# Will this change to a Trainium2 kernel pass its check?

The kernel runs 3 model parts in a row (ditl, mixerb, mamba370) on the 8 cores of one Trainium2 chip. It is written with Tile and Bass and kept as a source tree under src/, which a build step joins into one file. The check builds it, runs it in the instruction-level simulator with the race detector on, and compares the outputs with a reference. The source before the change passes.

## The change

~~~diff
--- a/src/common/memory_map.py
+++ b/src/common/memory_map.py
@@ -76,15 +76,15 @@
     _x = _put(f"x{_i}", [128, 1024], BF16, "boot", "norm1", at=110_208 if _i == 0 else None)
 _put("xh", [128, 4, 1024], BF16, "norm1", "norm1")
 _put("hT", [128, 8, 512], BF16, "norm1", "qkv")
-WORK = _put("qz_b", [128, 2, 256], BF16, "boot", "attn") - 1024
-_put("qz_a", [128, 2, 256], BF16, "boot", "attn")
+WORK = BUFFERS["hT"][0] + 8192
+for _n in ("b0", "b1", "a0", "a1"):
+    _put("qz_" + _n, [128, 256], BF16, "boot", "attn")
 for _n in "01":
     _put("kz_" + _n, [128, 512], BF16, "boot", "attn")
 _put("val", [128, 4, 2, 66], BF16, "boot", "attn")
 for _i in range(2):
     _put(f"probT_{_i}", [128, 4, 256], BF16, "attn", "attn")
-for _i in range(2):
-    _put(f"mix_{_i}", [128, 128], BF16, "attn", "attn")
+_put("mixed", [128, 2, 128], BF16, "attn", "attn")
 _at["next"] = WORK + 11_776
 _put("xo", [64, 1024], BF16, "boot", "norm1")
 _put("xoT", [128, 8, 64], F32, "norm1", "proj")
--- a/src/ditl/attention.py
+++ b/src/ditl/attention.py
@@ -1,11 +1,11 @@
 from concourse import mybir
 from src.ditl import mod, own, qkv
 from src.ditl.config import HALF, ROW_AT
-ALU, ACTF = mybir.AluOpType, mybir.ActivationFunctionType
+ALU, ACTF, BF16 = mybir.AluOpType, mybir.ActivationFunctionType, mybir.dt.bfloat16
 X = mybir.AxisListType.X
 UNITS = [(qt, head) for half in (1, 0) for head in (0, 1) for qt in (2 * half, 2 * half + 1)]
 S_BANKS, ST_BANKS, O_BANKS = (0, 1, 2), (3, 4, 5), (6, 7)
-TURN_AT = 256
+TURN_AT = 512
 def attend(prog):
     sb, pe, act, dve = prog.sb, prog.pe, prog.act, prog.dve
     with prog.section("attention") as sec:
@@ -18,18 +18,17 @@
         a.exponentials(0)
         a.rows(1)
         v.append(qkv.values(prog, sec, 2))
-        first = qkv.copy_values(prog, 0, v[1])
+        qkv.copy_values(prog, 0, v[1])
         a.exponentials(1)
         v.append(qkv.values(prog, sec, 3))
         a.ready = qkv.copy_values(prog, 1, v[3])
-        rest = mod.rest(prog, sec, first)
-        a.values(0, rest)
+        a.exped[2] = mod.rest(prog, sec, a.exped[2])
+        a.values(0)
         a.values(1)
         a.scale("b")
-        a.scores(4, 5)
+        a.lent = own.turn(prog, sec, a.filled[1])
         a.turn("b")
-        a.lent = own.turn(prog, sec, a.filled[1])
-        a.scores(6, 7)
+        a.scores(4, 5, 6, 7)
         for group in (2, 3):
             a.rows(group)
             a.exponentials(group)
@@ -37,16 +36,17 @@
             a.values(group)
         a.scale("a")
         a.turn("a")
-        sec.hold(pe, sb("qz_b"), sb("qz_a"), *prog.both("kz"), sb("val"), sb("ident"), sb("neg_max"), *prog.both("probT"), *prog.both("mix"))
-        sec.hold(act, sb("qz_b"), sb("qz_a"), *prog.both("probT"), *prog.banks.pairs)
-        sec.hold(dve, sb("stat2"), sb("neg_max"), sb("val"), *prog.both("mix"), *prog.banks.pairs)
+        queries = [a.queries(g) for g in range(4)]
+        sec.hold(pe, *queries, *prog.both("kz"), sb("val"), sb("ident"), sb("neg_max"), *prog.both("probT"), sb("mixed"))
+        sec.hold(act, *queries, *prog.both("probT"), *prog.banks.pairs)
+        sec.hold(dve, sb("stat2"), sb("neg_max"), sb("val"), sb("mixed"), *prog.banks.pairs)
 class Attention:
     def __init__(self, prog, sec):
         self.prog, self.sec = prog, sec
-        self.max, self.filled, self.exped, self.valued, self.scaled, self.sent = {}, {}, {}, {}, {}, {}
+        self.max, self.filled, self.exped, self.valued = {}, {}, {}, {}
         self.tiles = 0
     def queries(self, group):
-        return self.prog.sb("qz_b" if group < 2 else "qz_a")[:, group % 2, :]
+        return self.prog.sb(f"qz_{'ba'[group // 2]}{group % 2}")
     def scores(self, *units):
         prog, nc, sb, pe, dve = self.prog, self.prog.nc, self.prog.sb, self.prog.pe, self.prog.dve
         for u in units:
@@ -75,36 +75,34 @@
             pe.after(self.exped.get(n - 3))
             for i in range(2):
                 kt = 2 * pair + i
-                inst = nc.tensor.matmul(out[:, i * HALF : (i + 1) * HALF], sb(f"kz_{head}")[:, kt * 128 : (kt + 1) * 128], self.queries(group),
+                inst = nc.tensor.matmul(out[:, i * HALF : (i + 1) * HALF], sb(f"kz_{head}")[:, kt * 128 : (kt + 1) * 128], self.queries(group)[:],
                                         start=True, stop=True)
             act.after(pe.up(inst), self.valued.get(group - 2))
             self.exped[n] = act.up(nc.scalar.activation(prob[:, 2 * pair : 2 * pair + 2, :].rearrange("p k q -> p (k q)"), out, ACTF.Exp))
-    def values(self, group, *free):
+    def values(self, group):
         prog, nc, sb, pe, head = self.prog, self.prog.nc, self.prog.sb, self.prog.pe, group % 2
         prob = sb(f"probT_{head}")
-        pe.after(self.exped[2 * group + 1], self.ready, *free)
+        pe.after(self.exped[2 * group + 1], self.ready, self.sent if group == 2 else None)
         for i in range(2):
-            pe.after(self.sent.get(i) if group == 2 else None)
             out = prog.banks.f32(O_BANKS[i])[:, head * 66 : head * 66 + 65]
             for kt in range(4):
                 inst = nc.tensor.matmul(out, prob[:, kt, i * 128 : (i + 1) * 128], sb("val")[:, kt, head, 0:65], start=kt == 0, stop=kt == 3)
         self.valued[group] = pe.up(inst)
     def scale(self, half):
         prog, nc, sb, dve = self.prog, self.prog.nc, self.prog.sb, self.prog.dve
+        out = prog.banks.wide(O_BANKS[0] // 2, 132).rearrange("p b (h e) -> p b h e", h=2)
+        inv = sb("stat2")[:].rearrange("p (b h) -> p b h", b=2)
         dve.after(self.valued[1 if half == "b" else 3])
-        for i in range(2):
-            out = prog.banks.f32(O_BANKS[i])[:, 0:132].rearrange("p (h e) -> p h e", h=2)
-            inv = sb("stat2")[:, 2 * i : 2 * i + 2]
-            dve.after(dve.up(nc.vector.reciprocal(inv, out[:, :, 64])))
-            self.scaled[i] = dve.up(nc.vector.tensor_tensor(sb(f"mix_{i}")[:].rearrange("p (h e) -> p h e", h=2), out[:, :, 0:64],
-                                                            inv.unsqueeze(2).to_broadcast([128, 2, 64]), ALU.mult))
+        dve.after(dve.up(nc.vector.reciprocal(inv, out[:, :, :, 64])))
+        self.scaled = dve.up(nc.vector.tensor_tensor(sb("mixed")[:].rearrange("p b (h e) -> p b h e", h=2), out[:, :, :, 0:64],
+                                                     inv.unsqueeze(3).to_broadcast([128, 2, 2, 64]), ALU.mult))
     def turn(self, half):
         prog, nc, sb, pe, dve = self.prog, self.prog.nc, self.prog.sb, self.prog.pe, self.prog.dve
-        dest = sb("mixT_" + half)
+        dest, out = sb("mixT_" + half), prog.banks.pair(O_BANKS[0] // 2)[:].bitcast(BF16).rearrange("p (b c) -> p b c", b=2)[:, :, TURN_AT : TURN_AT + 128]
+        pe.after(self.scaled)
         for i in range(2):
-            out = prog.banks.b16(O_BANKS[i])[:, 2 * TURN_AT : 2 * TURN_AT + 128]
-            pe.after(self.scaled[i])
-            dve.after(pe.up(nc.tensor.transpose(out, sb(f"mix_{i}")[:], sb("ident")[:])))
-            self.sent[i] = dve.up(nc.vector.tensor_copy(dest[:, 4 * i : 4 * i + 4, :].rearrange("p r t -> p (r t)"), out))
-        self.sec.free(self.sent[1], dest)
+            inst = nc.tensor.transpose(out[:, i, :], sb("mixed")[:, i, :], sb("ident")[:])
+        dve.after(pe.up(inst))
+        self.sent = dve.up(nc.vector.tensor_copy(dest[:].rearrange("p (b r) t -> p b (r t)", b=2), out))
+        self.sec.free(self.sent, dest)
 
--- a/src/ditl/mod.py
+++ b/src/ditl/mod.py
@@ -2,7 +2,7 @@
 from src.common import idle
 ALU, X = mybir.AluOpType, mybir.AxisListType.X
 BANK, COND_BANK = 6, 4
-REST_BANK = 6
+REST_BANK = 5
 FIRST = {"a": 0, "b": 16}
 def project(prog, sec):
     nc, sb, pe, act = prog.nc, prog.sb, prog.pe, prog.act
--- a/src/ditl/qkv.py
+++ b/src/ditl/qkv.py
@@ -44,22 +44,16 @@
     kz, col, eighth = prog.both("kz"), sb("col_a"), sb("b_q8")
     act.after(act.up(nc.scalar.activation(eighth[:], col[:, B_Q : B_Q + 1], ACTF.Copy, scale=QK_SCALE)), ready)
     dve.after(ready)
-    def query(half, head):
-        rows, cols = HEADS[head], slice(HALF, 2 * HALF) if half == "b" else slice(0, HALF)
-        return act.up(nc.scalar.activation(sb("qz_" + half)[rows, head, :], q[rows, cols], ACTF.Identity, bias=eighth[rows, :], scale=QK_SCALE))
-    low, high = HEADS
-    sec.free(act.up(nc.scalar.activation(kz[0][low, :], k[low, :], ACTF.Identity, bias=col[low, B_K : B_K + 1])), kz[0])
-    m_q = dve.up(nc.vector.tensor_scalar(sb("qz_b")[low, 0, :], q[low, HALF:], col[low, B_Q : B_Q + 1], QK_SCALE, ALU.add, ALU.mult))
-    sec.free(m_q, sb("qz_b"))
-    m_k = dve.up(nc.vector.tensor_scalar(kz[1][high, :], k[high, :], col[high, B_K : B_K + 1], None, ALU.add))
-    sec.free(m_k, kz[1])
-    sec.free(query("b", 1), sb("qz_b"))
+    for head, rows in enumerate(HEADS):
+        sec.free(act.up(nc.scalar.activation(kz[head][rows, :], k[rows, :], ACTF.Identity, bias=col[rows, B_K : B_K + 1])), kz[head])
+        qz = sb(f"qz_b{head}")
+        m_q = dve.up(nc.vector.tensor_scalar(qz[rows, :], q[rows, HALF:], col[rows, B_Q : B_Q + 1], QK_SCALE, ALU.add, ALU.mult))
+        sec.free(m_q, qz)
     act.after(m_q)
-    query("a", 0)
-    m = query("a", 1)
-    sec.free(m, sb("qz_a"))
-    sec.hold(dve, prog.banks.pair(K_BANK // 2), col, sb("mod"))
-    sec.hold(act, prog.banks.pair(Q_BANK // 2), prog.banks.pair(K_BANK // 2), eighth, sb("mod"), col)
+    for head, rows in enumerate(HEADS):
+        qz = sb(f"qz_a{head}")
+        sec.free(act.up(nc.scalar.activation(qz[rows, :], q[rows, 0:HALF], ACTF.Identity, bias=eighth[rows, :], scale=QK_SCALE)), qz)
+    sec.hold(act, prog.banks.pair(Q_BANK // 2), eighth, sb("mod"), col)
 def values(prog, sec, j):
     nc, sb, pe = prog.nc, prog.sb, prog.pe
     hT, out = sb("hT"), prog.banks.f32(V_BANKS[j // 2])[:, j % 2 * 128 : (j % 2 + 1) * 128]
@@ -78,9 +72,9 @@
     with prog.section("frame") as sec:
         for head, rows in enumerate(reversed(HEADS)):
             for half in "ba":
-                nc.gpsimd.memset(sb("qz_" + half)[rows, head, :], 0.0)
+                nc.gpsimd.memset(sb(f"qz_{half}{head}")[rows, :], 0.0)
             pool.after(pool.up(nc.gpsimd.memset(kz[head][rows, :], 0.0)))
             nc.gpsimd.memset(kz[head][rows.start : rows.start + 1, :], 1.0)
         m = pool.up(nc.gpsimd.memset(val[:, :, :, 64:65], 1.0))
-        sec.free(m, sb("qz_b"), sb("qz_a"), *kz, val)
+        sec.free(m, *kz, val, *(sb(f"qz_{half}{head}") for half in "ba" for head in (0, 1)))
 
~~~

## Review

The change rewrites the attention tile layout, the rest bank in src/ditl/mod.py and the holds in src/ditl/qkv.py. What do lines 1 to 80 of src/ditl/attention.py hold before the change?

~~~text
$ cat -n src/ditl/attention.py | sed -n '1,80p'
1	from concourse import mybir
2	from src.ditl import mod, own, qkv
3	from src.ditl.config import HALF, ROW_AT
4	ALU, ACTF = mybir.AluOpType, mybir.ActivationFunctionType
5	X = mybir.AxisListType.X
6	UNITS = [(qt, head) for half in (1, 0) for head in (0, 1) for qt in (2 * half, 2 * half + 1)]
7	S_BANKS, ST_BANKS, O_BANKS = (0, 1, 2), (3, 4, 5), (6, 7)
8	TURN_AT = 256
9	def attend(prog):
10	    sb, pe, act, dve = prog.sb, prog.pe, prog.act, prog.dve
11	    with prog.section("attention") as sec:
12	        a = Attention(prog, sec)
13	        a.scores(0, 1, 2)
14	        v = [qkv.values(prog, sec, 0)]
15	        a.scores(3)
16	        a.rows(0)
17	        v.append(qkv.values(prog, sec, 1))
18	        a.exponentials(0)
19	        a.rows(1)
20	        v.append(qkv.values(prog, sec, 2))
21	        first = qkv.copy_values(prog, 0, v[1])
22	        a.exponentials(1)
23	        v.append(qkv.values(prog, sec, 3))
24	        a.ready = qkv.copy_values(prog, 1, v[3])
25	        rest = mod.rest(prog, sec, first)
26	        a.values(0, rest)
27	        a.values(1)
28	        a.scale("b")
29	        a.scores(4, 5)
30	        a.turn("b")
31	        a.lent = own.turn(prog, sec, a.filled[1])
32	        a.scores(6, 7)
33	        for group in (2, 3):
34	            a.rows(group)
35	            a.exponentials(group)
36	        for group in (2, 3):
37	            a.values(group)
38	        a.scale("a")
39	        a.turn("a")
40	        sec.hold(pe, sb("qz_b"), sb("qz_a"), *prog.both("kz"), sb("val"), sb("ident"), sb("neg_max"), *prog.both("probT"), *prog.both("mix"))
41	        sec.hold(act, sb("qz_b"), sb("qz_a"), *prog.both("probT"), *prog.banks.pairs)
42	        sec.hold(dve, sb("stat2"), sb("neg_max"), sb("val"), *prog.both("mix"), *prog.banks.pairs)
43	class Attention:
44	    def __init__(self, prog, sec):
45	        self.prog, self.sec = prog, sec
46	        self.max, self.filled, self.exped, self.valued, self.scaled, self.sent = {}, {}, {}, {}, {}, {}
47	        self.tiles = 0
48	    def queries(self, group):
49	        return self.prog.sb("qz_b" if group < 2 else "qz_a")[:, group % 2, :]
50	    def scores(self, *units):
51	        prog, nc, sb, pe, dve = self.prog, self.prog.nc, self.prog.sb, self.prog.pe, self.prog.dve
52	        for u in units:
53	            (qt, head), out = UNITS[u], prog.banks.f32(S_BANKS[u % 3])
54	            pe.after(self.max.get(u - 3), self.filled.get((u - 3) // 2), self.lent if u == 6 else None)
55	            m = pe.up(nc.tensor.matmul(out, self.queries(u // 2)[:, qt % 2 * 128 : (qt % 2 + 1) * 128], sb(f"kz_{head}")[:], start=True, stop=True))
56	            dve.after(m)
57	            self.max[u] = dve.up(nc.vector.tensor_reduce(sb("neg_max")[:, u : u + 1], out, X, ALU.max, negate=True))
58	    def rows(self, group):
59	        prog, nc, sb, pe, act = self.prog, self.prog.nc, self.prog.sb, self.prog.pe, self.prog.act
60	        at, bank = ROW_AT[group % 2], prog.banks.f32(S_BANKS[(2 * group + 1) % 3])
61	        pe.after(self.max[2 * group + 1])
62	        for i in range(2):
63	            u = 2 * group + i
64	            inst = nc.tensor.matmul(bank[at : at + 1, i * 128 : (i + 1) * 128], sb("neg_max")[:, u : u + 1], sb("ident")[:], start=True, stop=True)
65	        act.after(pe.up(inst))
66	        self.filled[group] = act.up(nc.scalar.copy(self.queries(group)[at : at + 1, :], bank[at : at + 1, 0:HALF]))
67	    def exponentials(self, group):
68	        prog, nc, sb, pe, act, head = self.prog, self.prog.nc, self.prog.sb, self.prog.pe, self.prog.act, group % 2
69	        prob = sb(f"probT_{head}")
70	        pe.after(self.filled[group])
71	        for pair in range(2):
72	            n = self.tiles
73	            self.tiles += 1
74	            out = prog.banks.f32(ST_BANKS[n % 3])
75	            pe.after(self.exped.get(n - 3))
76	            for i in range(2):
77	                kt = 2 * pair + i
78	                inst = nc.tensor.matmul(out[:, i * HALF : (i + 1) * HALF], sb(f"kz_{head}")[:, kt * 128 : (kt + 1) * 128], self.queries(group),
79	                                        start=True, stop=True)
80	            act.after(pe.up(inst), self.valued.get(group - 2))
~~~

Those lines showed scores, rows and exponentials in S_BANKS 0 to 2 and ST_BANKS 3 to 5, O_BANKS 6 and 7. What does the rest projection in src/ditl/mod.py write, wait for and hold, given that REST_BANK moves from 6 to 5?

~~~text
$ cat -n src/ditl/mod.py | sed -n '1,80p'
1	from concourse import mybir
2	from src.common import idle
3	ALU, X = mybir.AluOpType, mybir.AxisListType.X
4	BANK, COND_BANK = 6, 4
5	REST_BANK = 6
6	FIRST = {"a": 0, "b": 16}
7	def project(prog, sec):
8	    nc, sb, pe, act = prog.nc, prog.sb, prog.pe, prog.act
9	    w, cond, mine, ps = sb("w_mod_a"), sb("cond"), sb("mod_mine_a"), prog.banks.f32(BANK)
10	    idle.table(prog, "silu")
11	    row, col = sb("cond_in"), prog.banks.f32(COND_BANK)[:, 0:1]
12	    m = pe.up(nc.tensor.matmul(col, row[:], sb("ones_row")[0:1, 0:1], start=True, stop=True))
13	    sec.free(m, row, sb("ones_row"))
14	    act.after(m)
15	    m = act.up(nc.scalar.activation(cond[:], col, mybir.ActivationFunctionType.Silu))
16	    sec.free(m, prog.banks.pair(COND_BANK // 2))
17	    pe.after(m)
18	    for g in range(mine.shape[1]):
19	        inst = nc.tensor.matmul(ps[:, g : g + 1], w[:, g * 128 : (g + 1) * 128], cond[:], start=True, stop=True)
20	    m = pe.up(inst)
21	    sec.free(m, w, cond)
22	    act.after(m)
23	    m = act.up(nc.scalar.copy(mine[:], ps[:, 0 : mine.shape[1]]))
24	    sec.free(m, mine, prog.banks.pair(BANK // 2))
25	    idle.table(prog, "exp")
26	def rest(prog, sec, free):
27	    nc, sb = prog.nc, prog.sb
28	    prog.pe.after(free)
29	    w, cond, mine, ps = sb("w_mod_b"), sb("cond"), sb("mod_mine_b"), prog.banks.f32(REST_BANK)
30	    for g in range(mine.shape[1]):
31	        inst = nc.tensor.matmul(ps[:, g : g + 1], w[:, g * 128 : (g + 1) * 128], cond[:], start=True, stop=True)
32	    m = prog.pe.up(inst)
33	    sec.free(m, w, cond)
34	    prog.act.after(m)
35	    m = prog.act.up(nc.scalar.copy(mine[:], ps[:, 0 : mine.shape[1]]))
36	    sec.free(m, mine)
37	    return m
38	def add_up(prog, sec, part):
39	    nc, sb, dve = prog.nc, prog.sb, prog.dve
40	    every, first = sb("mod_all_" + part), FIRST[part]
41	    out = sb("mod")[:, first : first + every.shape[2]]
42	    dve.after(dve.up(nc.vector.tensor_reduce(out, every[:].rearrange("p r g -> p g r"), X, ALU.add)))
43	    m = dve.up(nc.vector.tensor_tensor(out, out, sb("col_m")[:, first : first + every.shape[2]], ALU.add))
44	    sec.free(m, every, sb("col_m"), sb("mod"))
45	    return m
46	def first(prog):
47	    with prog.section("mod_a") as sec:
48	        project(prog, sec)
49	def add_rest(prog):
50	    with prog.section("mod_sum") as sec:
51	        add_up(prog, sec, "b")
52	def add_ones(prog):
53	    nc, col, pool = prog.nc, prog.sb("col_m"), prog.pool
54	    with prog.section("mod_ones") as sec:
55	        for c in (1, 4):
56	            m = pool.up(nc.gpsimd.tensor_scalar(col[:, 8 * c : 8 * c + 8], col[:, 8 * c : 8 * c + 8], 1.0, None, ALU.add))
57	        sec.free(m, col)
58	def view(prog):
59	    return prog.sb("mod")[:].rearrange("p (c t) -> p c t", c=6)
~~~

What do the queries, keys and values of src/ditl/qkv.py write and wait for, and which banks do they hold?

~~~text
$ cat -n src/ditl/qkv.py | sed -n '1,80p'
1	from concourse import mybir
2	from src.common import idle
3	from src.ditl.mod import add_up, view
4	from src.ditl.config import B_K, B_Q, FT, HALF, QK_SCALE, SCALE1, SHIFT1
5	ALU, ACTF = mybir.AluOpType, mybir.ActivationFunctionType
6	Q_BANK, K_BANK, V_BANKS = 4, 5, (6, 7)
7	WARM_BANK = 7
8	ON_ACT = (2, 3, 7)
9	HEADS = (slice(0, 64), slice(64, 128))
10	def project(prog):
11	    nc, sb, banks = prog.nc, prog.sb, prog.banks
12	    pe, act, dve = prog.pe, prog.act, prog.dve
13	    hT, mod, col = sb("hT"), view(prog), sb("col_a")
14	    with prog.section("qkv") as sec:
15	        ready = add_up(prog, sec, "a")
16	        act.after(ready)
17	        dve.after(ready)
18	        made = []
19	        for ft in range(FT):
20	            src = banks.b16(ft // 2)[:, ft % 2 * 512 : (ft % 2 + 1) * 512]
21	            scale, shift = mod[:, SCALE1, ft : ft + 1], mod[:, SHIFT1, ft : ft + 1]
22	            if ft in ON_ACT:
23	                act.after(made[6] if ft == 7 else None)
24	                made.append(act.up(nc.scalar.activation(hT[:, ft, :], src, ACTF.Identity, bias=shift, scale=scale)))
25	            else:
26	                made.append(dve.up(nc.vector.tensor_scalar(hT[:, ft, :], src, scale, shift, ALU.mult, ALU.add)))
27	        sec.free(made[3], banks.pair(0))
28	        sec.free(made[1], banks.pair(0))
29	        sec.free(made[7], banks.pair(1))
30	        sec.free(made[5], banks.pair(1))
31	        idle.keep_warm(prog, sec, WARM_BANK, 2)
32	        q, k = banks.f32(Q_BANK), banks.f32(K_BANK)
33	        for ft in range(FT):
34	            pe.after(made[ft])
35	            nc.tensor.matmul(k, sb("w_k")[:, ft, :], hT[:, ft, :], start=ft == 0, stop=ft == FT - 1)
36	            inst = nc.tensor.matmul(q, sb("w_q")[:, ft, :], hT[:, ft, :], start=ft == 0, stop=ft == FT - 1)
37	        mq = pe.up(inst)
38	        sec.free(mq, sb("w_q"), sb("w_k"))
39	        for made_last in (made[6], made[7]):
40	            sec.free(made_last, hT)
41	        place(prog, sec, q, k, mq)
42	def place(prog, sec, q, k, ready):
43	    nc, sb, act, dve = prog.nc, prog.sb, prog.act, prog.dve
44	    kz, col, eighth = prog.both("kz"), sb("col_a"), sb("b_q8")
45	    act.after(act.up(nc.scalar.activation(eighth[:], col[:, B_Q : B_Q + 1], ACTF.Copy, scale=QK_SCALE)), ready)
46	    dve.after(ready)
47	    def query(half, head):
48	        rows, cols = HEADS[head], slice(HALF, 2 * HALF) if half == "b" else slice(0, HALF)
49	        return act.up(nc.scalar.activation(sb("qz_" + half)[rows, head, :], q[rows, cols], ACTF.Identity, bias=eighth[rows, :], scale=QK_SCALE))
50	    low, high = HEADS
51	    sec.free(act.up(nc.scalar.activation(kz[0][low, :], k[low, :], ACTF.Identity, bias=col[low, B_K : B_K + 1])), kz[0])
52	    m_q = dve.up(nc.vector.tensor_scalar(sb("qz_b")[low, 0, :], q[low, HALF:], col[low, B_Q : B_Q + 1], QK_SCALE, ALU.add, ALU.mult))
53	    sec.free(m_q, sb("qz_b"))
54	    m_k = dve.up(nc.vector.tensor_scalar(kz[1][high, :], k[high, :], col[high, B_K : B_K + 1], None, ALU.add))
55	    sec.free(m_k, kz[1])
56	    sec.free(query("b", 1), sb("qz_b"))
57	    act.after(m_q)
58	    query("a", 0)
59	    m = query("a", 1)
60	    sec.free(m, sb("qz_a"))
61	    sec.hold(dve, prog.banks.pair(K_BANK // 2), col, sb("mod"))
62	    sec.hold(act, prog.banks.pair(Q_BANK // 2), prog.banks.pair(K_BANK // 2), eighth, sb("mod"), col)
63	def values(prog, sec, j):
64	    nc, sb, pe = prog.nc, prog.sb, prog.pe
65	    hT, out = sb("hT"), prog.banks.f32(V_BANKS[j // 2])[:, j % 2 * 128 : (j % 2 + 1) * 128]
66	    nc.tensor.matmul(out, sb("ones_row")[0:1, 0:128], sb("b_v")[:], start=True, stop=False)
67	    for ft in range(FT):
68	        inst = nc.tensor.matmul(out, hT[:, ft, j * 128 : (j + 1) * 128], sb("w_v")[:, ft, :], start=False, stop=ft == FT - 1)
69	    m = pe.up(inst)
70	    sec.free(m, hT, sb("w_v"), sb("b_v"), sb("ones_row"))
71	    return m
72	def copy_values(prog, i, ready):
73	    dst, src = prog.sb("val")[:, 2 * i : 2 * i + 2, :, 0:64], prog.banks.f32(V_BANKS[i])[:, 0:256].rearrange("p (j h e) -> p j h e", j=2, h=2)
74	    prog.dve.after(ready)
75	    return prog.dve.up(prog.nc.vector.tensor_copy(dst, src))
76	def frame(prog):
77	    nc, sb, pool, kz, val = prog.nc, prog.sb, prog.pool, prog.both("kz"), prog.sb("val")
78	    with prog.section("frame") as sec:
79	        for head, rows in enumerate(reversed(HEADS)):
80	            for half in "ba":
~~~

The four new query tiles take 4 times 512 bytes and mixed takes 512 bytes, equal to the old sizes, so WORK and later offsets stay. Hazards to settle: PSUM bank 5 shared by rest and k or ST scores, bank pair 3 shared by values and transposes, lost releases of banks, and wait counts. Where are the methods up, after, free, hold and section defined, which set how waits and releases are counted?

~~~text
$ grep -rnE 'def |^class ' src/common
src/common/idle.py:2:def table(prog, name):
src/common/idle.py:4:def keep_warm(prog, sec, bank, n):
src/common/arena.py:4:def _bytes(shape, dtype):
src/common/arena.py:9:def check_plan():
src/common/arena.py:16:class Arena:
src/common/arena.py:17:    def __init__(self, nc):
src/common/arena.py:26:    def __getitem__(self, name):
src/common/banks.py:4:class Banks:
src/common/banks.py:5:    def __init__(self, nc):
src/common/banks.py:7:    def pair(self, i):
src/common/banks.py:9:    def f32(self, bank):
src/common/banks.py:11:    def b16(self, bank):
src/common/banks.py:13:    def wide(self, i, cols):
src/common/stream.py:2:class Queue:
src/common/stream.py:3:    def __init__(self, tc, name, engine):
src/common/stream.py:8:class Stream:
src/common/stream.py:9:    def __init__(self, prog):
src/common/stream.py:13:    def run(self, name, loads, queue="sp", after=None):
src/common/lanes.py:2:class Lane:
src/common/lanes.py:3:    def __init__(self, tc, name, engine):
src/common/lanes.py:6:    def up(self, inst):
src/common/lanes.py:10:    def after(self, *marks):
src/common/lanes.py:14:class Section:
src/common/lanes.py:15:    def __init__(self, prog, name):
src/common/lanes.py:17:    def __enter__(self):
src/common/lanes.py:23:    def free(self, mark, *tensors):
src/common/lanes.py:25:    def hold(self, lane, *tensors):
src/common/lanes.py:27:    def loaded(self, sem, count, *tensors):
src/common/lanes.py:29:    def __exit__(self, kind, value, trace):
src/common/lanes.py:37:def make_lanes(tc):
src/common/mlp.py:4:def up_gelu(prog, sec, w, tiles, hid, bias, banks, scale):
src/common/mlp.py:14:def gelu_scaled(prog, outs, done, factor, pre, hid, bias):
src/common/mlp.py:22:def down_parts(prog, sec, w, hid, parts, made, groups, free=(), midway=None):
src/common/mlp.py:48:def rows_of(w):
src/common/mlp.py:50:def add_up(prog, sec, out, parts, begun=False):
src/common/memory_map.py:12:def _put(name, shape, dtype, born, dies, at=None):
src/common/consts.py:5:def first(prog):
src/common/consts.py:23:def later(prog):
src/common/consts.py:32:def columns(prog, name, bank):
src/common/consts.py:35:def turn_columns(prog, sec, name, bank):
(74 lines in all)
~~~

How does src/common/lanes.py count, order and release, and what do marks mean when several are passed or None?

~~~text
$ cat -n src/common/lanes.py | sed -n '1,60p'
1	ENGINES = ("pe", "act", "dve", "pool")
2	class Lane:
3	    def __init__(self, tc, name, engine):
4	        self.name, self.eng, self.n = name, engine, 0
5	        self.sem = tc.alloc_semaphore("lane_" + name)
6	    def up(self, inst):
7	        inst.then_inc(self.sem, 1)
8	        self.n += 1
9	        return (self, self.n)
10	    def after(self, *marks):
11	        for m in marks:
12	            if m is not None:
13	                self.eng.wait_ge(m[0].sem, m[1])
14	class Section:
15	    def __init__(self, prog, name):
16	        self.prog, self.name, self.done, self.held = prog, name, {}, []
17	    def __enter__(self):
18	        for lane in self.prog.lanes:
19	            lane.n = 0
20	        self.guard = self.prog.tc.tile_critical(name=self.name, done=self.done)
21	        self.guard.__enter__()
22	        return self
23	    def free(self, mark, *tensors):
24	        self.done.setdefault((mark[0].sem, mark[1]), []).extend(t[:] for t in tensors)
25	    def hold(self, lane, *tensors):
26	        self.held.append((lane, tensors))
27	    def loaded(self, sem, count, *tensors):
28	        self.done.setdefault((sem, count), []).extend(t[:] for t in tensors)
29	    def __exit__(self, kind, value, trace):
30	        if kind is None:
31	            for lane, tensors in [h for h in self.held if h[0].n]:
32	                self.free((lane, lane.n), *tensors)
33	            for lane in self.prog.lanes:
34	                if lane.n:
35	                    self.done.setdefault((lane.sem, lane.n), [])
36	        return self.guard.__exit__(kind, value, trace)
37	def make_lanes(tc):
38	    nc = tc.nc
39	    return [Lane(tc, n, e) for n, e in zip(ENGINES, (nc.tensor, nc.scalar, nc.vector, nc.gpsimd))]
~~~

Each mark is a lane and a count; done maps pairs of a semaphore and a count to tensors, and holds use the final lane count. How do b16 and wide in src/common/banks.py form their views, and does the changed bitcast of a whole pair match them?

~~~text
$ cat -n src/common/banks.py | sed -n '1,20p'
1	from concourse import mybir
2	F32, BF16 = mybir.dt.float32, mybir.dt.bfloat16
3	WORDS = 512
4	class Banks:
5	    def __init__(self, nc):
6	        self.pairs = [nc.alloc_psum_tensor(f"pair{i}", [128, 2 * WORDS], F32) for i in range(4)]
7	    def pair(self, i):
8	        return self.pairs[i]
9	    def f32(self, bank):
10	        return self.pairs[bank // 2][:, bank % 2 * WORDS : (bank % 2 + 1) * WORDS]
11	    def b16(self, bank):
12	        return self.f32(bank).bitcast(BF16)
13	    def wide(self, i, cols):
14	        return self.pairs[i][:].rearrange("p (b c) -> p b c", b=2)[:, :, :cols]
~~~

Banks are views of four tensor pairs. Which lines of src/ditl/attention.py follow line 80, where values, scale and turn lie?

~~~text
$ cat -n src/ditl/attention.py | sed -n '80,112p'
80	            act.after(pe.up(inst), self.valued.get(group - 2))
81	            self.exped[n] = act.up(nc.scalar.activation(prob[:, 2 * pair : 2 * pair + 2, :].rearrange("p k q -> p (k q)"), out, ACTF.Exp))
82	    def values(self, group, *free):
83	        prog, nc, sb, pe, head = self.prog, self.prog.nc, self.prog.sb, self.prog.pe, group % 2
84	        prob = sb(f"probT_{head}")
85	        pe.after(self.exped[2 * group + 1], self.ready, *free)
86	        for i in range(2):
87	            pe.after(self.sent.get(i) if group == 2 else None)
88	            out = prog.banks.f32(O_BANKS[i])[:, head * 66 : head * 66 + 65]
89	            for kt in range(4):
90	                inst = nc.tensor.matmul(out, prob[:, kt, i * 128 : (i + 1) * 128], sb("val")[:, kt, head, 0:65], start=kt == 0, stop=kt == 3)
91	        self.valued[group] = pe.up(inst)
92	    def scale(self, half):
93	        prog, nc, sb, dve = self.prog, self.prog.nc, self.prog.sb, self.prog.dve
94	        dve.after(self.valued[1 if half == "b" else 3])
95	        for i in range(2):
96	            out = prog.banks.f32(O_BANKS[i])[:, 0:132].rearrange("p (h e) -> p h e", h=2)
97	            inv = sb("stat2")[:, 2 * i : 2 * i + 2]
98	            dve.after(dve.up(nc.vector.reciprocal(inv, out[:, :, 64])))
99	            self.scaled[i] = dve.up(nc.vector.tensor_tensor(sb(f"mix_{i}")[:].rearrange("p (h e) -> p h e", h=2), out[:, :, 0:64],
100	                                                            inv.unsqueeze(2).to_broadcast([128, 2, 64]), ALU.mult))
101	    def turn(self, half):
102	        prog, nc, sb, pe, dve = self.prog, self.prog.nc, self.prog.sb, self.prog.pe, self.prog.dve
103	        dest = sb("mixT_" + half)
104	        for i in range(2):
105	            out = prog.banks.b16(O_BANKS[i])[:, 2 * TURN_AT : 2 * TURN_AT + 128]
106	            pe.after(self.scaled[i])
107	            dve.after(pe.up(nc.tensor.transpose(out, sb(f"mix_{i}")[:], sb("ident")[:])))
108	            self.sent[i] = dve.up(nc.vector.tensor_copy(dest[:, 4 * i : 4 * i + 4, :].rearrange("p r t -> p (r t)"), out))
109	        self.sec.free(self.sent[1], dest)
~~~

Line 61 of src/ditl/qkv.py loses the DVE hold of pair 2, col_a and mod. What do the docs say of tile_critical?

~~~text
$ grep -rnE 'tile_critical|done=|bank bound|cross.*bank|span.*bank|free dim|dimensions|same bank' docs
(library or docs, not printed)
~~~

The docs grep pointed to docs/trainium-docs/programming-models/02-tile.md, lines 118 to 160, for critical sections. Views with three free dimensions already occur, in copy_values. Does a tile listed under one lane's final count count as finished even if another lane's accesses are unlisted, as after the loss of the DVE hold?

~~~text
$ cat -n docs/trainium-docs/programming-models/02-tile.md | sed -n '116,166p'
(library or docs, not printed)
~~~

Lines 147 to 157 showed, for a section with done=, that a tile counts as finished when all its keys are reached, that Tile holds a body instruction back until the preceding accesses to its tensors are done, and that an increment of a listed semaphore waits for the previous section's count. What do the docs say of PSUM accesses by Vector and Scalar that cross a 2 KiB bank, or of two engines on one bank?

~~~text
$ grep -rnE '(PSUM|psum).*(bank|2 ?Ki?B).*(both|two|one|cross|span|adjacent|multiple|same)|multi-bank|several banks|[34]D|AP.*(max|at most|up to).*dim' docs/trainium-docs
(library or docs, not printed)
~~~

The docs grep pointed to docs/trainium-docs/memories/01-sbuf.md line 64, on reads crossing PSUM rows. Does that rule admit the bf16 copy in turn and the float32 reads in scale over banks 6 and 7?

~~~text
$ cat -n docs/trainium-docs/memories/01-sbuf.md | sed -n '37,82p'
(library or docs, not printed)
~~~

How does docs/trainium-docs/memories/02-psum.md, around lines 189 to 215, define a conflict, and does it count two readers of one bank?

~~~text
$ cat -n docs/trainium-docs/memories/02-psum.md | sed -n '160,215p'
(library or docs, not printed)
~~~

The documents showed that float32 PSUM steps across 2 KiB rows were measured on Vector and Scalar, the bf16 form not stated, and that unordered accesses by two engines, two reads included, to one bank and quadrant conflict. The bf16 copy over banks 6 and 7 stays open by the page, but those lines name no simulator refusal of it.

## Verdict

1. Bytes: four 512-byte qz tiles replace two of 1024, and mixed (512) replaces two of 256, so offsets and WORK stay.
2. Bank 5: rest waits for exped[2], the exp that read bank 5 at n=2. Its ACT copy becomes exped[2], and n=5 waits for that. values(0) waits for ready, whose DVE count follows the copy out of bank 6. This closes bank 5.
3. qkv: in place, the only bank that DVE reads is 4. ACT reads bank 5, then waits for m_q (head 1, last on DVE) before it reads bank 4. This closes the bank conflict. ACT's final count follows DVE's last, so the lost DVE hold of pair 2, col_a and mod is covered.
4. Banks 6 and 7: PE waits for scaled, DVE for the transposes, and values(2) for sent. The next scale follows DVE's wait for the transposes, which PE issued after its wait for scaled, so mixed and stat2 are ordered. The transposes keep bf16 columns 512 to 639.
5. Scores: unit 6 waits for lent. Units 4 and 5 keep their max and filled waits.
6. Views: shapes agree, with at most three free dimensions. The page lists float32 steps across banks as measured. Whether the build takes the bf16 copy across banks, and the tensor_tensor view, was not read. This risk weighs most, stays open, and likely passes.

Forecast: passes.

## The check

~~~text
tile_stack_ditl_mixerb_mamba370.py: 49 modules, 1906 lines
Relative error of output 0 in the simulator: 2.399e-03
Relative error of output 1 in the simulator: 4.913e-03
Relative error of output 2 in the simulator: 6.450e-03
1 passed
~~~

## What the pass rests on

The check agrees: the kernel passed, and the bf16 view across banks was accepted. The reads of bank 4 by both DVE and ACT in place of src/ditl/qkv.py are ordered by act.after(m_q) in the lines read, and that wait also stands in for the dropped DVE hold. Does the check report a conflict when that one line is gone?

In place of src/ditl/qkv.py, DVE reads q in bank 4 for qz_b0 and qz_b1, and ACT reads q in bank 4 for qz_a0 and qz_a1 on the same partitions. The line act.after(m_q) makes ACT wait for the last of the DVE reads. It also makes ACT's final count cover DVE, which no longer holds pair 2. Without it, the waits of ACT in place are for its own eighth activation and for PE's mq, and neither covers the DVE reads of q, so two engines access one bank and quadrant unordered. The race detector should report a bank conflict on bank 4.

~~~diff
--- a/src/ditl/qkv.py
+++ b/src/ditl/qkv.py
@@ -49,7 +49,6 @@
         qz = sb(f"qz_b{head}")
         m_q = dve.up(nc.vector.tensor_scalar(qz[rows, :], q[rows, HALF:], col[rows, B_Q : B_Q + 1], QK_SCALE, ALU.add, ALU.mult))
         sec.free(m_q, qz)
-    act.after(m_q)
     for head, rows in enumerate(HEADS):
         qz = sb(f"qz_a{head}")
         sec.free(act.up(nc.scalar.activation(qz[rows, :], q[rows, 0:HALF], ACTF.Identity, bias=eighth[rows, :], scale=QK_SCALE)), qz)
~~~

The build likely succeeds, and the run should stop in the race detector with a PsumBankConflict between an ACT activation and a DVE tensor_scalar that both read q in bank 4, pair2.

~~~text
tile_stack_ditl_mixerb_mamba370.py: 49 modules, 1905 lines
E   concourse.bass_interp.WorkerRaceCondition: Worker process crashed during simulation: 1 (exit code 1), 2 (exit code 1), 3 (exit code 1), 4 (exit code 1), 5 (exit code 1), 6 (exit code 1), 7 (exit code 1), 8 (exit code 1)
E   Worker 1 raised bass_rust.PsumBankConflict: PSUM bank conflict (core 0): Activation READ(pair2) and the earlier DVE READ(pair2) both use PSUM bank 4, partitions 0-31, and nothing orders them: the earlier instruction is DVE instruction #24 and engine Activation is only synchronized with DVE instructions through #23. Two engines may not access one 2048-byte PSUM bank within the same 32-partition quadrant at the same time, reads included and whether or not their bytes overlap (here partitions 0-63 on DVE and 0-63 on Activation): the bank is one single-ported RAM per partition and the hardware does not arbitrate. On trn2 the NEFF runs to completion and NRT reports TRAINIUM_NC_ERROR_TYPE_PSUM_COLLISION (NRT_EXEC_COMPLETED_WITH_ERR, code 1004), a colliding read can return corrupted data and a colliding Activation or DVE write is mostly dropped; measured for every pairing of a PE write, an Activation read or write and a DVE read or write in one block, clean across quadrants and across banks. Order the two with a semaphore wait, or put them on different banks. (neuron-cc's scheduler fenc
E   Prior Instruction I-571 : DVE TensorScalarPtr wait:S[lane_act]>=16 out=[dt.bfloat16@timed_kernel/qz_b0_160_set:[[256, 64], [1, 256]]] in=[dt.float32@pair2_set+256:[[1024, 64], [1, 256]], dt.float32@timed_kernel/col_a_109_set:[[14, 64], [1, 1]], 0.125] op0=AluOpType.add reverse0=False op1=AluOpType.mult reverse1=False apply_transpose=False is_tensor_scalar_addr=False is_scalar_tensor_tensor=False is_tensor_tensor_scan=False negate_second_output=False  update:S[lane_dve]++1 layer=timed_kernel
E   Current Instruction I-574 : ACT Activation out=[dt.bfloat16@timed_kernel/qz_a0_162_set:[[256, 64], [1, 256]]] in=[dt.float32@pair2_set:[[1024, 64], [1, 256]], dt.float32@timed_kernel/b_q8_130_set:[[1, 64], [1, 1]], 0.125, 0] func=ActivationFunctionType.Identity  update:S[lane_act]++1 layer=timed_kernel
E   Prior READ AP: PhysicalAccessPattern(ap=[[1024, 64], [1, 256]], offset=256, dtype=dt.float32, dynamic_ap_info=None, memref='pair2', memsetref='pair2_set', shape_register=None, bass_ap=None)
E   Current READ AP: PhysicalAccessPattern(ap=[[1024, 64], [1, 256]], offset=0, dtype=dt.float32, dynamic_ap_info=None, memref='pair2', memsetref='pair2_set', shape_register=None, bass_ap=None)
E   Prior Instruction Traceback:
E     File "test_sim_stack_ditl_mixerb_mamba370.py", line 1161, in test_tile_stack_ditl_mixerb_mamba370
E       _rtest()
E     File "test_sim_stack_ditl_mixerb_mamba370.py", line 867, in test_tile_stack_ditl_mixerb_mamba370
E       _ret = tile_stack_ditl_mixerb_mamba370_kernel(tc, ins, outs)
E     File "src/main.py:8, in tile_stack_ditl_mixerb_mamba370_kernel
E       schedule__run(tc, ins, outs)
E     File "src/schedule.py:26, in schedule__run
E       ditl_plan__begin(prog)
E     File "src/ditl/plan.py:10, in ditl_plan__begin
E       ditl_qkv__project(prog)
E     File "src/ditl/qkv.py:41, in ditl_qkv__project
E       ditl_qkv__place(prog, sec, q, k, mq)
E     File "src/ditl/qkv.py:50, in ditl_qkv__place
E       m_q = dve.up(nc.vector.tensor_scalar(qz[rows, :], q[rows, ditl_config__HALF:], col[rows, ditl_config__B_Q : ditl_config__B_Q + 1], ditl_config__QK_SCALE, ditl_qkv__ALU.add, ditl_qkv__ALU.mult))
E   Current Instruction Traceback:
E     File "test_sim_stack_ditl_mixerb_mamba370.py", line 1161, in test_tile_stack_ditl_mixerb_mamba370
E       _rtest()
E     File "test_sim_stack_ditl_mixerb_mamba370.py", line 867, in test_tile_stack_ditl_mixerb_mamba370
E       _ret = tile_stack_ditl_mixerb_mamba370_kernel(tc, ins, outs)
E     File "src/main.py:8, in tile_stack_ditl_mixerb_mamba370_kernel
E       schedule__run(tc, ins, outs)
E     File "src/schedule.py:26, in schedule__run
E       ditl_plan__begin(prog)
E     File "src/ditl/plan.py:10, in ditl_plan__begin
E       ditl_qkv__project(prog)
E     File "src/ditl/qkv.py:41, in ditl_qkv__project
E       ditl_qkv__place(prog, sec, q, k, mq)
E     File "src/ditl/qkv.py:54, in ditl_qkv__place
E       sec.free(act.up(nc.scalar.activation(qz[rows, :], q[rows, 0:ditl_config__HALF], ditl_qkv__ACTF.Identity, bias=eighth[rows, :], scale=ditl_config__QK_SCALE)), qz)
E   (The other workers' errors are in this exception's `raised`, and on stderr.)
1 failed
~~~

## Why

In place of src/ditl/qkv.py, the changed kernel has DVE read q in bank 4 for qz_b0 and qz_b1, and ACT read it for qz_a0 and qz_a1. The line act.after(m_q) makes ACT wait on lane_dve for the later DVE read. The changed kernel passed; with just that line removed, worker 1 raised PsumBankConflict on bank 4, partitions 0-31, between the DVE read for qz_b0 and the ACT read for qz_a0. The runs do not isolate the orders around mod.rest in bank 5, those by scaled and sent around mixed and banks 6 and 7, or the dropped DVE hold. Where ACT read q from partitions of bank 4 that DVE had also read, the wait on m_q held, and the changed kernel without it failed although both accesses were reads.

Read before the verdict: src/ditl/attention.py:1-80, src/ditl/mod.py:1-80, src/ditl/qkv.py:1-80, src/common/lanes.py:1-60, src/common/banks.py:1-20, src/ditl/attention.py:80-112, docs/trainium-docs/programming-models/02-tile.md:116-166, docs/trainium-docs/memories/01-sbuf.md:37-82, docs/trainium-docs/memories/02-psum.md:160-215.
